# Will this change to a Trainium2 kernel pass its check?

The kernel runs 3 model parts in a row (loftr, citri, dsdec) on the 8 cores of one Trainium2 chip. It is written with Tile and Bass and kept as a source tree under src/, which a build step joins into one file. The check builds it, runs it in the instruction-level simulator with the race detector on, and compares the outputs with a reference. The source before the change passes.

## The change

~~~diff
--- a/src/citri/down.py
+++ b/src/citri/down.py
@@ -25,7 +25,6 @@
         if o == 0:
             stream.wait(nc.tensor, k, WDOWN)
             nc.tensor.wait_ge(k.small.bdown, 16)
-            nc.tensor.wait_ge(k.act, act)
             for i in range(8):
                 nc.tensor.matmul(out[i], a.brow[:, i // 4, i % 4 * 128:i % 4 * 128 + 128], a.pat[:], start=i == 0, stop=False, skip_group_check=True)
         elif o > 1:
--- a/src/citri/norm.py
+++ b/src/citri/norm.py
@@ -7,21 +7,19 @@
         engine.wait_ge(k.pe, pe - 2 + i)
         for src, b, c, m in conv.parts(a, i):
             copy(a.ub[:, b, c], src).then_inc(sem, 1)
-    n = u = n._replace(act=n.act + 4, dve=n.dve + 2)
-    n = fill(0, n)
-    nc.tensor.wait_ge(k.act, u.act)
-    nc.tensor.wait_ge(k.dve, u.dve)
-    n = norms.mean(k, n, a.ones10[:], 2, 128, [a.ub[:, b, :] for b in range(8)], a.mu2[:])
-    n = fill(1, n)
+    n = n._replace(act=n.act + 4, dve=n.dve + 2)
+    nc.tensor.wait_ge(k.act, n.act)
+    nc.tensor.wait_ge(k.dve, n.dve)
+    n = m = norms.mean(k, n, a.ones10[:], 2, 128, [a.ub[:, b, :] for b in range(8)], a.mu2[:])
+    n = fill(1, fill(0, n))
     spans = (slice(0, 3), slice(3, 6), slice(6, 8))
-    n = norms.center(k, n, [(src, a.c2[:, b, c], a.mu2[:, c], m) for i in range(3) for src, b, c, m in conv.parts(a, i)],
-                     [(a.c2[:, s, :], a.c2q[:, s, :], 2 * i + 2) for i, s in enumerate(spans)])
-    squares = n.act
+    n = c = norms.center(k, n, m.act, [(src, a.c2[:, b, cols], a.mu2[:, cols], count) for i in range(3) for src, b, cols, count in conv.parts(a, i)],
+                         [(a.c2[:, s, :], a.c2q[:, s, :], 2 * i + 2) for i, s in enumerate(spans)])
+    n = w = norms.weigh(k, n, a.c2, a.vc2, [(VEC["g_a"] + b, c.act - 2 + s // 3) for s, b in enumerate(ORDER)])
     n = fill(2, n)
-    n = norms.deviation(k, n, a.ones10[:], 3, 128, [(a.c2q[:, b, :], squares - 2 + b // 3) for b in range(8)], a.eps[:, 1:2], a.rs3[:])
-    act = n.act
+    n = d = norms.deviation(k, n, a.ones10[:], 3, 128, [(a.c2q[:, b, :], c.act - 2 + b // 3) for b in range(8)], a.eps[:, 1:2], a.rs3[:])
     n = fill(3, n)
-    return norms.scale(k, n, act, a.c2, a.rs3[:], a.h3, 128, a.vc2, [VEC["g_a"] + b for b in ORDER])
+    return norms.scale(k, n, d.act, w.dve, a.c2, a.rs3[:], a.h3, 128)
 def bias(k, n):
     k.nc.vector.wait_ge(k.act, n.act)
     bias = k.a.vc2[:, VEC["b_a"]:VEC["b_a"] + 8].rearrange("p (h q) -> p q h", h=2)
--- a/src/citri/up.py
+++ b/src/citri/up.py
@@ -13,7 +13,7 @@
         out = a.f32(o % 4)
         if o >= 4 or not own:
             nc.tensor.wait_ge(k.act, n.act + o - 3 if o >= 4 else free[o])
-        ready = [[(k.dve, dve - 7 + i), stream.landed(k, WUP + b // 4)] if own and o == 0 else [] for i, b in enumerate(ORDER)]
+        ready = [[(k.dve, dve - 1 + i // 4), stream.landed(k, WUP + b // 4)] if own and o == 0 else [] for i, b in enumerate(ORDER)]
         product(k, out[:, 0:width], ((block(a.wup, b, o), x[:, i, 0:width], *ready[i]) for i, b in enumerate(ORDER))).then_inc(k.pe, 1)
         if own:
             at = VEC["b_up"] + o
--- a/src/common/norms.py
+++ b/src/common/norms.py
@@ -7,15 +7,20 @@
     nc.scalar.wait_ge(k.pe, n.pe + 1)
     nc.scalar.copy(mu, out).then_inc(k.act, 1)
     return n._replace(pe=n.pe + 1, act=n.act + 1)
-def center(k, n, parts, squares):
+def center(k, n, act, parts, squares):
     nc = k.nc
-    nc.vector.wait_ge(k.act, n.act)
+    nc.vector.wait_ge(k.act, act)
     for src, out, mu, m in parts:
         nc.vector.tensor_tensor(out, src, spread(mu, 1, m), OP.subtract).then_inc(k.dve, 1)
     for src, out, after in squares:
         nc.scalar.wait_ge(k.dve, n.dve + after)
         nc.scalar.activation(out=out, in_=src, func=AF.Square).then_inc(k.act, 1)
     return n._replace(act=n.act + len(squares), dve=n.dve + len(parts))
+def weigh(k, n, c, vectors, blocks):
+    for b, (g, act) in enumerate(blocks):
+        k.nc.vector.wait_ge(k.act, act)
+        k.nc.vector.tensor_scalar(c[:, b, :], c[:, b, :], vectors[:, g:g + 1], None, OP.mult).then_inc(k.dve, 1)
+    return n._replace(dve=n.dve + len(blocks))
 def deviation(k, n, ones, bank, width, squares, eps, rstd):
     nc = k.nc
     out = k.a.f32(bank)[:, 0:width]
@@ -25,10 +30,11 @@
     nc.scalar.wait_ge(k.act, n.act + 1)
     nc.scalar.activation(out=rstd, in_=rstd, func=AF.Exp, scale=-0.5).then_inc(k.act, 1)
     return n._replace(pe=n.pe + 1, act=n.act + 2)
-def scale(k, n, act, c, rstd, out, width, vectors, gains):
-    nc = k.nc
-    nc.vector.wait_ge(k.act, act)
-    for b, g in enumerate(gains):
-        nc.vector.scalar_tensor_tensor(out[:, b, 0:width], c[:, b, :], vectors[:, g:g + 1], rstd, OP.mult, OP.mult).then_inc(k.dve, 1)
-    return n._replace(dve=n.dve + len(gains))
+def scale(k, n, act, dve, c, rstd, out, width):
+    m = c.shape[1] // 2
+    k.nc.vector.wait_ge(k.dve, dve)
+    k.nc.vector.wait_ge(k.act, act)
+    for s in (slice(0, m), slice(m, 2 * m)):
+        k.nc.vector.tensor_tensor(out[:, s, 0:width], c[:, s, :], spread(rstd, 1, m), OP.mult).then_inc(k.dve, 1)
+    return n._replace(dve=n.dve + 2)
 
--- a/src/dsdec/cache.py
+++ b/src/dsdec/cache.py
@@ -10,25 +10,26 @@
     k.nc.vector.tensor_copy(k.a.wukT[:].rearrange("p h c -> p (h c)"), k.a.bf(bank)).then_inc(k.dve, 1)
     return n._replace(dve=n.dve + 1)
 def turned(k, n, first, banks):
-    for i, (*pair, act, dve) in enumerate(banks):
+    for i, (*pair, one, two) in enumerate(banks):
         for h in range(2):
-            k.nc.tensor.wait_ge(*((k.dve, dve) if h else (k.act, act)))
+            k.nc.tensor.wait_ge(*(one, two)[h])
             if h == 0:
                 stream.wait(k.nc.tensor, k, LAT[first + i])
             cols = [slice(128 * (2 * h + c), 128 * (2 * h + c) + 128) for c in range(2)]
             transposes.turn(k, pair[h], ((k.a.lat[first + i][:, j, cols[c]], c * 512 + j * 128) for c in range(2) for j in range(4))).then_inc(k.pe, 1)
     return n._replace(pe=n.pe + 2 * len(banks))
-def copied(k, n, first, banks, pe, alone=False):
+def copied(k, n, first, banks, pe, alone=False, halves=(0, 1)):
     nc = k.nc
     act, dve = (nc.scalar, nc.scalar.copy, k.act), (nc.vector, nc.vector.tensor_copy, k.dve)
     for i, (*pair, _, _) in enumerate(banks):
-        for h, (engine, copy, sem) in enumerate((dve if alone else act, dve)):
+        for h in halves:
+            engine, copy, sem = (dve if alone else act, dve)[h]
             engine.wait_ge(k.pe, pe + 2 * i + h + 1)
             copy(k.a.latT[first + i][:, 2 * h:2 * h + 2, :].rearrange("p c s -> p (c s)"), k.a.bf(pair[h])).then_inc(sem, 1)
     m = len(banks)
-    return n._replace(act=n.act + (0 if alone else m), dve=n.dve + (2 * m if alone else m))
+    return n._replace(act=n.act + (0 if alone else m), dve=n.dve + (len(halves) * m if alone else m))
 def latents(k, n, first, banks):
-    banks = [(x, y, n.act + left, n.dve + left) for x, y, left in banks]
+    banks = [(x, y, (k.act, n.act + left), (k.dve, n.dve + left)) for x, y, left in banks]
     return copied(k, turned(k, n, first, banks), first, banks, n.pe)
 def rotary(k, n, banks):
     nc, a = k.nc, k.a
--- a/src/loftr/mlp.py
+++ b/src/loftr/mlp.py
@@ -14,14 +14,15 @@
     consts.warm(k, 1, 6)
     nc.tensor.wait_ge(k.act, n.act)
     nc.tensor.wait_ge(k.dve, n.dve)
-    n = norms.mean(k, n, a.ones5[:], 7, NP, [a.x1b[:, b, :] for b in range(4)], a.mu1[:])
+    n = m = norms.mean(k, n, a.ones5[:], 7, NP, [a.x1b[:, b, :] for b in range(4)], a.mu1[:])
     n = wait(n)
-    n = norms.center(k, n, [(half[h], a.c1[:, 2 * h:2 * h + 2, :], a.mu1[:], 2) for h in range(2)],
-                     [(a.c1[:, 2 * h:2 * h + 2, :], a.c1q[:, 2 * h:2 * h + 2, :], h + 1) for h in range(2)])
+    n = c = norms.center(k, n, m.act, [(half[h], a.c1[:, 2 * h:2 * h + 2, :], a.mu1[:], 2) for h in range(2)],
+                         [(a.c1[:, 2 * h:2 * h + 2, :], a.c1q[:, 2 * h:2 * h + 2, :], h + 1) for h in range(2)])
+    n = w = norms.weigh(k, n, a.c1, a.vc1, [(VEC["g_m"] + b, c.act - 1 + b // 2) for b in range(4)])
     n = filled(n)
-    n = norms.deviation(k, n, a.ones5[:], 0, NP, [(a.c1q[:, b, :], n.act - 1 + b // 2) for b in range(4)], a.eps[:, 0:1], a.rs2[:])
-    n = more(n)
-    return norms.scale(k, n, n.act, a.c1, a.rs2[:], a.h2, NP, a.vc1, [VEC["g_m"] + b for b in range(4)])
+    n = d = norms.deviation(k, n, a.ones5[:], 0, NP, [(a.c1q[:, b, :], c.act - 1 + b // 2) for b in range(4)], a.eps[:, 0:1], a.rs2[:])
+    n = more(n, m.act)
+    return norms.scale(k, n, d.act, w.dve, a.c1, a.rs2[:], a.h2, NP)
 def bias(k, n):
     k.nc.vector.wait_ge(k.act, n.act)
     k.nc.vector.tensor_copy(k.a.h2[:, :, NP:NP + 1], k.a.vc1[:, VEC["b_m"]:VEC["b_m"] + 4].unsqueeze(2)).then_inc(k.dve, 1)
@@ -33,7 +34,7 @@
         out = a.f32(1 + o % 4)
         if o >= 4:
             nc.tensor.wait_ge(k.act, n.act + o - 3)
-        product(k, out[:, 0:NP + 1], ((block(a.wmup, i, o), a.h2[:, i, :], *[(k.dve, n.dve - 3 + i)] * (o == 0)) for i in range(4))).then_inc(k.pe, 1)
+        product(k, out[:, 0:NP + 1], ((block(a.wmup, i, o), a.h2[:, i, :], *[(k.dve, n.dve - 1 + i // 2)] * (o == 0)) for i in range(4))).then_inc(k.pe, 1)
         at = VEC["b_mup"] + o
         nc.vector.wait_ge(k.pe, n.pe + o + 1)
         nc.vector.tensor_tensor(a.gb1[:, o:o + 1], out[:, NP:NP + 1], a.vc1[:, at:at + 1], OP.add).then_inc(k.dve, 1)
--- a/src/schedule.py
+++ b/src/schedule.py
@@ -75,10 +75,10 @@
         n = o = oproj.run(k, n, m.dve)
         n = mlp.bias(k, n)
         late = []
-        def more(n):
-            late.extend((n.pe, ((0, 7, n.act - 1, 0),)))
+        def more(n, act):
+            late.extend((n.pe, ((7, 0, (k.act, act), (k.act, n.act - 1)),)))
             return cache.turned(k, n, 1, late[1])
-        n = mlp.norm(k, n, *between(k, 0, (3, 4, 0, 0)), more)
+        n = mlp.norm(k, n, *between(k, 0, (3, 4, (k.act, 0), (k.act, 0))), more)
         n = mlp.up(k, n)
         n = cache.copied(k, n, 1, late[1], late[0], alone=True)
         vectors.vectors(k)
@@ -93,7 +93,7 @@
         c = n.pe
         n = norm2.bias(k, vectors.blank(k, n))
         k.nc.gpsimd.nop().then_inc(k.mark.begun, 1)
-        pe, one, two = [], ((4, 6, n.act + 5, 0),), []
+        pe, one, two = [], ((4, 6, (k.act, n.act + 5), (k.act, 0)),), []
         def fill(i, n):
             pe.append(n.pe)
             if i == 0:
@@ -101,8 +101,8 @@
             if i == 1:
                 return cache.turned(k, n, 2, one)
             if i == 2:
-                n = cache.copied(k, n, 2, one, pe[1], alone=True)
-                two.append((7, 4, 0, n.dve))
+                n = cache.copied(k, n, 2, one, pe[1], alone=True, halves=(0,))
+                two.append((7, 4, (k.act, 0), (k.dve, n.dve)))
                 return n
             k.nc.scalar.wait_ge(k.act, n.act)
             k.nc.scalar.nop().then_inc(k.mark.norm3, 1)
@@ -111,16 +111,16 @@
         n = norm2.run(k, n, c, fill)
         k.nc.vector.wait_ge(k.dve, n.dve)
         k.nc.vector.nop().then_inc(k.mark.h3, 1)
+        h3 = n.dve
+        n = cache.copied(k, n, 2, one, pe[1], alone=True, halves=(1,))
         k.nc.scalar.wait_ge(k.act, n.act)
         k.nc.scalar.nop().then_inc(k.mark.y0r, 1)
         close(k, n, "dense")
     k.tc.no_sync_barrier()
-    return n, pe[3], two
-def half(k, n, pe, two):
+    return n, h3, pe[3], two
+def half(k, n, dve, pe, two):
     with section(k, "pair", "01237", plan2.PAIR, ("gate", 3, "e2s psend", "45")):
         n = vectors.pad(k, n, k.a.wgate)
-        dve = n.dve
-        n = cache.copied(k, n, 3, two, pe)
         n = up.run(k, n, True, dve)
         n = vectors.gains(k, n, k.a.wq3, 0, 384, *(stream.landed(k, plan3.WQ + i) for i in range(stream.PIECES)))
         before = n.act
@@ -128,7 +128,7 @@
         stream.run(k, plan2.WSQ, [load2.squeeze(k), load3.keys(k), load2.excite(k)])
         load3.latent(k)
         n = up.run(k, n, False, free=[before - 3 + b for b in range(4)], between=down.rows(k, n, before))
-        n = n._replace(pe=n.pe + 1)
+        n = cache.copied(k, n._replace(pe=n.pe + 1), 3, two, pe)
         n = gate.sums(k, n, k.mark.gate)
         m, act = n, n.act
         n = down.partial(k, n, range(1), act)
~~~

## Review

The change reorders the latent copies and the pair section in src/schedule.py. What does src/schedule.py show in lines 1 to 80 about sections, banks and the order of phases?

~~~text
$ cat -n src/schedule.py | sed -n '1,80p'
1	from src.citri import conv, down, gate, pair, up
2	from src.citri import load as load2
3	from src.citri import norm as norm2
4	from src.citri import out as out2
5	from src.citri import plan as plan2
6	from src.common import consts, rows, stream
7	from src.common.kernel import START
8	from src.common.sections import close, section, solo
9	from src.dsdec import cache, context, final, latent, scores, vectors, weights
10	from src.dsdec import down as down3
11	from src.dsdec import load as load3
12	from src.dsdec import mlp as mlp3
13	from src.dsdec import oproj as oproj3
14	from src.dsdec import plan as plan3
15	from src.dsdec import query as query3
16	from src.loftr import kv, load, mlp, norm, oproj, out, query, state
17	from src.loftr import plan as plan1
18	def first(k):
19	    with section(k, "state", "01234567", plan1.STATE, ("state", 4, "ssend"), ("taps", 1, "vc2")):
20	        load.start(k)
21	        n = consts.fixed(k, START)
22	        n = kv.counts(k, state.blank(k, n))
23	        k.nc.tensor.wait_ge(k.dve, 1)
24	        consts.warm(k, 3, 38)
25	        n = g = norm.gains(k, n)
26	        consts.warm(k, 3, 8)
27	        n = s = norm.stats(k, n, 0)
28	        n = r = norm.rows(k, n, 0, s.act)
29	        consts.warm(k, 3, 24)
30	        n, ready = norm.blocks(k, n, 0, r.pe, g.act)
31	        n = load2.taps(k, n, k.mark.taps)
32	        n = s = norm.stats(k, n, 1)
33	        n = p = kv.first(k, n, 0, ready)
34	        n = u = norm.rows(k, n, 1, s.act)
35	        n = m = kv.low(k, n, 0, p.pe)
36	        n, ready = norm.blocks(k, n, 1, u.pe, g.act)
37	        n = e = kv.power(k, n, 0, m.dve)
38	        k.nc.tensor.wait_ge(k.pool, 3)
39	        n = p = kv.second(k, n, 0, ready)
40	        n = m = kv.low(k, n, 1, p.pe)
41	        n = kv.keys(k, n, 0, e.act)
42	        n = p = kv.first(k, n, 1)
43	        n = e = kv.power(k, n, 1, m.dve)
44	        n = kv.values(k, n, 0, p.pe)
45	        n = p = kv.second(k, n, 1)
46	        f = n
47	        n = kv.keys(k, n, 1, e.act)
48	        n = kv.values(k, n, 1, p.pe)
49	        consts.warm(k, 5, 4)
50	        kv.state(k, f, 0, k.mark.state)
51	        n = kv.state(k, n, 1, k.mark.state)
52	        n = query.project(k, n)
53	        n = consts.means(k, n)
54	        close(k, n, "state")
55	    return n
56	def between(k, b, bank):
57	    before = []
58	    def wait(n):
59	        before.append(n.pe)
60	        return cache.turned(k, n, b, (bank,))
61	    return wait, lambda n: cache.copied(k, n, b, (bank,), before[0], alone=True)
62	def second(k, n):
63	    a = k.a
64	    with section(k, "dense", "4567", plan1.DENSE + plan2.DENSE, ("begun", 1, "h3 y0r"), ("norm3", 1, "wup", "0123")):
65	        k.nc.sync.wait_ge(k.dve, n.dve - 3)
66	        up, rest = load.weights(k, "w_mup", "w_mdown")
67	        stream.run(k, plan1.WO, [*load.weights(k, "w_o"), load3.cache(k, 0), *stream.pieces(up), load3.cache(k, 1), *stream.pieces(rest)])
68	        n = conv.diagonals(k, n, range(8))
69	        n = down.begin(k, n)
70	        n = state.total(k, n)
71	        n = query.mix(k, n)
72	        m = n
73	        n = oproj.begin(k, n)
74	        n = load.columns(k, n)
75	        n = o = oproj.run(k, n, m.dve)
76	        n = mlp.bias(k, n)
77	        late = []
78	        def more(n):
79	            late.extend((n.pe, ((0, 7, n.act - 1, 0),)))
80	            return cache.turned(k, n, 1, late[1])
~~~

Lines 1 to 80 show the section dense on banks 4567 with mark begun releasing h3 y0r and norm3 releasing 0123; more still hands in the latent transposes there. What do lines 80 to 158 of src/schedule.py show of norm2, the end of the section and the pair section?

~~~text
$ cat -n src/schedule.py | sed -n '80,158p'
80	            return cache.turned(k, n, 1, late[1])
81	        n = mlp.norm(k, n, *between(k, 0, (3, 4, 0, 0)), more)
82	        n = mlp.up(k, n)
83	        n = cache.copied(k, n, 1, late[1], late[0], alone=True)
84	        vectors.vectors(k)
85	        n = vectors.turn(k, n)
86	        n = mlp.down(k, n)
87	        stream.run(k, plan2.WUP, [*load2.up(k), *(load3.cache(k, b) for b in range(2, 4))])
88	        stream.run(k, plan2.WDOWN, [load2.down(k, o.pe), *load3.queries(k)])
89	        down.bias(k)
90	        n, ready = conv.edges(k, n)
91	        n = load2.columns(k, vectors.columns(k, n, 2), 3)
92	        n = conv.run(k, n, ready)
93	        c = n.pe
94	        n = norm2.bias(k, vectors.blank(k, n))
95	        k.nc.gpsimd.nop().then_inc(k.mark.begun, 1)
96	        pe, one, two = [], ((4, 6, n.act + 5, 0),), []
97	        def fill(i, n):
98	            pe.append(n.pe)
99	            if i == 0:
100	                return out.copy(k, out.turn(k, n), n.pe + 2, (0,))
101	            if i == 1:
102	                return cache.turned(k, n, 2, one)
103	            if i == 2:
104	                n = cache.copied(k, n, 2, one, pe[1], alone=True)
105	                two.append((7, 4, 0, n.dve))
106	                return n
107	            k.nc.scalar.wait_ge(k.act, n.act)
108	            k.nc.scalar.nop().then_inc(k.mark.norm3, 1)
109	            k.nc.scalar.preload_act_table_set("gelu_apprx_tanh_and_others")
110	            return out.copy(k, cache.turned(k, n, 3, two), pe[0] + 2, (1, 2))
111	        n = norm2.run(k, n, c, fill)
112	        k.nc.vector.wait_ge(k.dve, n.dve)
113	        k.nc.vector.nop().then_inc(k.mark.h3, 1)
114	        k.nc.scalar.wait_ge(k.act, n.act)
115	        k.nc.scalar.nop().then_inc(k.mark.y0r, 1)
116	        close(k, n, "dense")
117	    k.tc.no_sync_barrier()
118	    return n, pe[3], two
119	def half(k, n, pe, two):
120	    with section(k, "pair", "01237", plan2.PAIR, ("gate", 3, "e2s psend", "45")):
121	        n = vectors.pad(k, n, k.a.wgate)
122	        dve = n.dve
123	        n = cache.copied(k, n, 3, two, pe)
124	        n = up.run(k, n, True, dve)
125	        n = vectors.gains(k, n, k.a.wq3, 0, 384, *(stream.landed(k, plan3.WQ + i) for i in range(stream.PIECES)))
126	        before = n.act
127	        stream.behind(k, 1)
128	        stream.run(k, plan2.WSQ, [load2.squeeze(k), load3.keys(k), load2.excite(k)])
129	        load3.latent(k)
130	        n = up.run(k, n, False, free=[before - 3 + b for b in range(4)], between=down.rows(k, n, before))
131	        n = n._replace(pe=n.pe + 1)
132	        n = gate.sums(k, n, k.mark.gate)
133	        m, act = n, n.act
134	        n = down.partial(k, n, range(1), act)
135	        n = gate.squeeze(k, n, k.mark.gate)
136	        n = vectors.gains(k, n, k.a.wkv, 0, 72, (k.small.latent, 16))
137	        n = down.partial(k, n, range(1, 8), act)
138	        close(k, n, "pair")
139	    return n
140	def third(k, n):
141	    a = k.a
142	    with section(k, "gate", "01234567", plan3.GATE, ("kvs", 1, "kvs"), ("qs", 2, "qs y1r")):
143	        stream.behind(k, 2)
144	        stream.run(k, plan3.LAT[4], load3.third(k))
145	        t = cache.turn_keys(k, n, 5)
146	        n = gate.excite(k, t, lambda n: cache.copy_keys(k, n, 5, t.pe))
147	        n = w = down.own(k, n, range(4))
148	        n = gate.forward(k, n)
149	        n = q = query3.project(k, n)
150	        n = query3.absorb(k, n, q, k.mark.qs, k.mark.kvs)
151	        n = down.gated(k, n, 0, w.pe)
152	        n = w = down.own(k, n, range(4, 8))
153	        k.nc.tensor.wait_ge(k.mark.qs, 2)
154	        k.nc.tensor.wait_ge(k.mark.kvs, 1)
155	        n = cache.rotary(k, n, (1, 2, 3))
156	        n = g = down.gated(k, n, 1, w.pe)
157	        n = cache.latents(k, n, 4, ((4, 0, 0), (5, 1, 0)))
158	        n = out2.turn(k, n, g.dve, k.mark.y1r)
~~~

Lines 62 to 80 of src/schedule.py gave the start of the dense section. The change alters waits of turned. What does src/dsdec/cache.py show as writers and readers of the latent tiles and their banks before the change?

~~~text
$ cat -n src/dsdec/cache.py | sed -n '1,70p'
1	from src.common import stream
2	from src.dsdec.plan import LAT, ROT, WUK
3	from src.common import transposes
4	def turn_keys(k, n, bank):
5	    stream.wait(k.nc.tensor, k, WUK)
6	    transposes.turn(k, bank, ((k.a.wuk[:, c, h, :], h * 512 + c * 128) for h in range(2) for c in range(4))).then_inc(k.pe, 1)
7	    return n._replace(pe=n.pe + 1)
8	def copy_keys(k, n, bank, pe):
9	    k.nc.vector.wait_ge(k.pe, pe)
10	    k.nc.vector.tensor_copy(k.a.wukT[:].rearrange("p h c -> p (h c)"), k.a.bf(bank)).then_inc(k.dve, 1)
11	    return n._replace(dve=n.dve + 1)
12	def turned(k, n, first, banks):
13	    for i, (*pair, act, dve) in enumerate(banks):
14	        for h in range(2):
15	            k.nc.tensor.wait_ge(*((k.dve, dve) if h else (k.act, act)))
16	            if h == 0:
17	                stream.wait(k.nc.tensor, k, LAT[first + i])
18	            cols = [slice(128 * (2 * h + c), 128 * (2 * h + c) + 128) for c in range(2)]
19	            transposes.turn(k, pair[h], ((k.a.lat[first + i][:, j, cols[c]], c * 512 + j * 128) for c in range(2) for j in range(4))).then_inc(k.pe, 1)
20	    return n._replace(pe=n.pe + 2 * len(banks))
21	def copied(k, n, first, banks, pe, alone=False):
22	    nc = k.nc
23	    act, dve = (nc.scalar, nc.scalar.copy, k.act), (nc.vector, nc.vector.tensor_copy, k.dve)
24	    for i, (*pair, _, _) in enumerate(banks):
25	        for h, (engine, copy, sem) in enumerate((dve if alone else act, dve)):
26	            engine.wait_ge(k.pe, pe + 2 * i + h + 1)
27	            copy(k.a.latT[first + i][:, 2 * h:2 * h + 2, :].rearrange("p c s -> p (c s)"), k.a.bf(pair[h])).then_inc(sem, 1)
28	    m = len(banks)
29	    return n._replace(act=n.act + (0 if alone else m), dve=n.dve + (2 * m if alone else m))
30	def latents(k, n, first, banks):
31	    banks = [(x, y, n.act + left, n.dve + left) for x, y, left in banks]
32	    return copied(k, turned(k, n, first, banks), first, banks, n.pe)
33	def rotary(k, n, banks):
34	    nc, a = k.nc, k.a
35	    stream.wait(nc.tensor, k, ROT)
36	    for i in range(3):
37	        bank = a.bf(banks[i])
38	        transposes.turn(k, banks[i], ((a.rot[:, 2 * i + b, j, :], b * 512 + j * 128) for b in range(2) for j in range(4))).then_inc(k.pe, 1)
39	        engine, copy, sem = ((nc.scalar, nc.scalar.copy, k.act) if i == 1 else (nc.vector, nc.vector.tensor_copy, k.dve))
40	        engine.wait_ge(k.pe, n.pe + i + 1)
41	        copy(a.rotT[:, 2 * i:2 * i + 2, :].rearrange("p b s -> p (b s)"), bank[0:64, :]).then_inc(sem, 1)
42	    return n._replace(pe=n.pe + 3, act=n.act + 1, dve=n.dve + 2)
~~~

The diff rewrites the LayerNorm helpers. What does src/common/norms.py show in full before the change, including the engine of each step and the return counts?

~~~text
$ cat -n src/common/norms.py | sed -n '1,40p'
1	from src.common.ops import AF, OP, spread
2	from src.common.gemm import product
3	def mean(k, n, ones, bank, width, rounded, mu):
4	    nc = k.nc
5	    out = k.a.f32(bank)[:, 0:width]
6	    product(k, out, ((ones, r) for r in rounded)).then_inc(k.pe, 1)
7	    nc.scalar.wait_ge(k.pe, n.pe + 1)
8	    nc.scalar.copy(mu, out).then_inc(k.act, 1)
9	    return n._replace(pe=n.pe + 1, act=n.act + 1)
10	def center(k, n, parts, squares):
11	    nc = k.nc
12	    nc.vector.wait_ge(k.act, n.act)
13	    for src, out, mu, m in parts:
14	        nc.vector.tensor_tensor(out, src, spread(mu, 1, m), OP.subtract).then_inc(k.dve, 1)
15	    for src, out, after in squares:
16	        nc.scalar.wait_ge(k.dve, n.dve + after)
17	        nc.scalar.activation(out=out, in_=src, func=AF.Square).then_inc(k.act, 1)
18	    return n._replace(act=n.act + len(squares), dve=n.dve + len(parts))
19	def deviation(k, n, ones, bank, width, squares, eps, rstd):
20	    nc = k.nc
21	    out = k.a.f32(bank)[:, 0:width]
22	    product(k, out, ((ones, s, (k.act, after)) for s, after in squares)).then_inc(k.pe, 1)
23	    nc.scalar.wait_ge(k.pe, n.pe + 1)
24	    nc.scalar.activation(out=rstd, in_=out, func=AF.Ln, bias=eps).then_inc(k.act, 1)
25	    nc.scalar.wait_ge(k.act, n.act + 1)
26	    nc.scalar.activation(out=rstd, in_=rstd, func=AF.Exp, scale=-0.5).then_inc(k.act, 1)
27	    return n._replace(pe=n.pe + 1, act=n.act + 2)
28	def scale(k, n, act, c, rstd, out, width, vectors, gains):
29	    nc = k.nc
30	    nc.vector.wait_ge(k.act, act)
31	    for b, g in enumerate(gains):
32	        nc.vector.scalar_tensor_tensor(out[:, b, 0:width], c[:, b, :], vectors[:, g:g + 1], rstd, OP.mult, OP.mult).then_inc(k.dve, 1)
33	    return n._replace(dve=n.dve + len(gains))
~~~

The diff rewrites the second norm. What does src/citri/norm.py show in full before the change, including the order of blocks, banks and waits?

~~~text
$ cat -n src/citri/norm.py | sed -n '1,40p'
1	from src.citri import conv
2	from src.citri.config import ORDER, VEC
3	from src.common import consts, norms
4	def run(k, n, pe, fill):
5	    nc, a = k.nc, k.a
6	    for i, (engine, copy, sem) in enumerate(((nc.scalar, nc.scalar.copy, k.act), (nc.vector, nc.vector.tensor_copy, k.dve), (nc.scalar, nc.scalar.copy, k.act))):
7	        engine.wait_ge(k.pe, pe - 2 + i)
8	        for src, b, c, m in conv.parts(a, i):
9	            copy(a.ub[:, b, c], src).then_inc(sem, 1)
10	    n = u = n._replace(act=n.act + 4, dve=n.dve + 2)
11	    n = fill(0, n)
12	    nc.tensor.wait_ge(k.act, u.act)
13	    nc.tensor.wait_ge(k.dve, u.dve)
14	    n = norms.mean(k, n, a.ones10[:], 2, 128, [a.ub[:, b, :] for b in range(8)], a.mu2[:])
15	    n = fill(1, n)
16	    spans = (slice(0, 3), slice(3, 6), slice(6, 8))
17	    n = norms.center(k, n, [(src, a.c2[:, b, c], a.mu2[:, c], m) for i in range(3) for src, b, c, m in conv.parts(a, i)],
18	                     [(a.c2[:, s, :], a.c2q[:, s, :], 2 * i + 2) for i, s in enumerate(spans)])
19	    squares = n.act
20	    n = fill(2, n)
21	    n = norms.deviation(k, n, a.ones10[:], 3, 128, [(a.c2q[:, b, :], squares - 2 + b // 3) for b in range(8)], a.eps[:, 1:2], a.rs3[:])
22	    act = n.act
23	    n = fill(3, n)
24	    return norms.scale(k, n, act, a.c2, a.rs3[:], a.h3, 128, a.vc2, [VEC["g_a"] + b for b in ORDER])
25	def bias(k, n):
26	    k.nc.vector.wait_ge(k.act, n.act)
27	    bias = k.a.vc2[:, VEC["b_a"]:VEC["b_a"] + 8].rearrange("p (h q) -> p q h", h=2)
28	    k.nc.vector.tensor_copy(k.a.h3[:, :, 128].rearrange("p (q h) -> p q h", h=2), bias).then_inc(k.dve, 1)
29	    return n._replace(dve=n.dve + 1)
~~~

The diff removes a wait from src/citri/down.py. What does src/citri/down.py show of the banks, waits and counts around it?

~~~text
$ cat -n src/citri/down.py | sed -n '1,70p'
1	from src.citri.config import NEXT, SUM, VEC
2	from src.citri.pair import HALF
3	from src.citri.plan import WDOWN
4	from src.common import stream
5	from src.common.gemm import block, product
6	from src.common.ops import AF, OP
7	W, BANK = 14, 5
8	def begin(k, n):
9	    a = k.a
10	    k.nc.gpsimd.memset(a.pat[:, 0:6], 1.0).then_inc(k.pool, 1)
11	    k.nc.gpsimd.memset(a.pat[:, 6:7], 128.0).then_inc(k.pool, 1)
12	    k.nc.gpsimd.memset(a.pat[:, 7:14], 0.0).then_inc(k.pool, 1)
13	    return n._replace(pool=n.pool + 3)
14	def bias(k):
15	    k.nc.sync.dma_start(out=k.a.brow[0:1, 0:2, :].rearrange("o i c -> o (i c)"), in_=k.ins["citri_b_down0"].rearrange("(o c) -> o c", o=1)).then_inc(k.small.bdown, 16)
16	def rows(k, n, act):
17	    nc, a = k.nc, k.a
18	    out = [a.f32(BANK)[:, o * W:o * W + W] for o in range(8)]
19	    def piece(i):
20	        nc.tensor.wait_ge(k.act, act + i + 1)
21	        for o in range(8):
22	            ins = nc.tensor.matmul(out[o], block(a.wdown, i, o), a.hid2[:, i, :, NEXT.start:SUM + 1:2], start=False, stop=i == 7, skip_group_check=True)
23	        return ins
24	    def between(o):
25	        if o == 0:
26	            stream.wait(nc.tensor, k, WDOWN)
27	            nc.tensor.wait_ge(k.small.bdown, 16)
28	            nc.tensor.wait_ge(k.act, act)
29	            for i in range(8):
30	                nc.tensor.matmul(out[i], a.brow[:, i // 4, i % 4 * 128:i % 4 * 128 + 128], a.pat[:], start=i == 0, stop=False, skip_group_check=True)
31	        elif o > 1:
32	            piece(o - 2)
33	        if o == 7:
34	            piece(6)
35	            piece(7).then_inc(k.pe, 1)
36	    return between
37	def partial(k, n, blocks, act):
38	    nc, a = k.nc, k.a
39	    for i, o in enumerate(blocks):
40	        out = a.f32(o % 4)[:, 0:128]
41	        if o >= 4:
42	            nc.tensor.wait_ge(k.act, act + o - 3)
43	        product(k, out, ((block(a.wdown, i, o), a.hid2[:, i, 1, 0:128]) for i in range(8))).then_inc(k.pe, 1)
44	        at = VEC["b_down"] + o
45	        bias = a.vc2[:, at:at + 1]
46	        (nc.scalar if o < 5 else nc.vector).wait_ge(k.pe, n.pe + i + 1)
47	        if o < 5:
48	            nc.scalar.activation(out=a.psend[:, o, :], in_=out, func=AF.Identity, bias=bias).then_inc(k.act, 1)
49	        else:
50	            nc.vector.tensor_scalar(a.psend[:, o, :], out, bias, None, OP.add).then_inc(k.dve, 1)
51	    late = sum(o >= 5 for o in blocks)
52	    return n._replace(pe=n.pe + len(blocks), act=n.act + len(blocks) - late, dve=n.dve + late)
53	def own(k, n, blocks):
54	    for o in blocks:
55	        out = k.a.f32(6 + o // 4)
56	        product(k, out[:, o % 4 * 128:o % 4 * 128 + 128], ((block(k.a.wdown, i, o), k.a.hid2[:, i, 0, 0:128]) for i in range(8)), start=o % 4 == 0, stop=False, shared=True)
57	        if o % 4 == 3:
58	            k.nc.tensor.wait_ge(k.pair.parts, HALF)
59	            k.nc.tensor.matmul(out[:], k.a.ident[:], k.a.precv[:, o - 3:o + 1, :], start=False, stop=True, skip_group_check=True).then_inc(k.pe, 1)
60	            n = n._replace(pe=n.pe + 1)
61	    return n
62	def gated(k, n, h, pe):
63	    a = k.a
64	    k.nc.vector.wait_ge(k.pe, pe)
65	    for o in range(4 * h, 4 * h + 4):
66	        src = a.f32(6 + h)[:, o % 4 * 128:o % 4 * 128 + 128]
67	        k.nc.vector.scalar_tensor_tensor(a.y1T[:, o, :], src, a.gl[:, 2, o:o + 1], a.y0o[:, o % 4, :], OP.mult, OP.add).then_inc(k.dve, 1)
68	    return n._replace(dve=n.dve + 4)
~~~

The diff changes the wait of the up product on the vector count. What does src/citri/up.py show of its banks, free counts and the two runs?

~~~text
$ cat -n src/citri/up.py | sed -n '1,60p'
1	from src.citri.config import ORDER, SUM, VEC
2	from src.citri.pair import HALF
3	from src.citri.plan import WUP
4	from src.common import stream
5	from src.common.gemm import block, product
6	from src.common.ops import AF, OP
7	def run(k, n, own, dve=0, free=(), between=None):
8	    nc, a = k.nc, k.a
9	    x, j, width = (a.h3, 0, 129) if own else (a.h3p, 1, 128)
10	    if not own:
11	        nc.tensor.wait_ge(k.pair.h3, HALF)
12	    for o in range(8):
13	        out = a.f32(o % 4)
14	        if o >= 4 or not own:
15	            nc.tensor.wait_ge(k.act, n.act + o - 3 if o >= 4 else free[o])
16	        ready = [[(k.dve, dve - 7 + i), stream.landed(k, WUP + b // 4)] if own and o == 0 else [] for i, b in enumerate(ORDER)]
17	        product(k, out[:, 0:width], ((block(a.wup, b, o), x[:, i, 0:width], *ready[i]) for i, b in enumerate(ORDER))).then_inc(k.pe, 1)
18	        if own:
19	            at = VEC["b_up"] + o
20	            nc.vector.wait_ge(k.pe, n.pe + o + 1)
21	            nc.vector.tensor_tensor(a.gb2[:, o:o + 1], out[:, 128:129], a.vc2[:, at:at + 1], OP.add).then_inc(k.dve, 1)
22	            nc.scalar.wait_ge(k.dve, n.dve + o + 1)
23	        nc.scalar.wait_ge(k.pe, n.pe + o + 1)
24	        with nc.allow_low_precision(reason="sums of 128 positions as operands of PE"):
25	            nc.scalar.activation(out=a.hid2[:, o, j, 0:128], in_=out[:, 0:128], func=AF.Gelu_apprx_tanh, bias=a.gb2[:, o:o + 1],
26	                                 accum_out=a.hid2[:, o, j, SUM:SUM + 1]).then_inc(k.act, 1)
27	        if between:
28	            between(o)
29	    return n._replace(pe=n.pe + 8, act=n.act + 8, dve=n.dve + (8 if own else 0))
~~~

The lines of src/citri/up.py show that the own run waits on k.dve from dve - 7 on and takes banks 0 to 3; the other files read showed the norm helpers and rows in bank 5. Hazards named: latent banks 4, 6 and 7 now read later, the fill order against banks 2 and 3, the lost bank 5 wait. Banks 4 and 5 of the pair section go with mark gate at 3. Copies of banks 7 and 4 now follow up.run. Which lines of src/citri/gate.py raise mark gate, and which banks does gate use?

~~~text
$ cat -n src/citri/gate.py | sed -n '1,70p'
1	from src.citri.config import NEXT, VEC
2	from src.citri.down import BANK, W
3	from src.citri.plan import WEX, WSQ
4	from src.common import exchange, stream
5	from src.common.ops import AF, AX, OP, spread
6	from src.common.gemm import product
7	ROWS, X, SQ = slice(0, 96), slice(96, 120), 120
8	def sums(k, n, mark):
9	    nc, a = k.nc, k.a
10	    y = a.f32(BANK)[:, 0:8 * W].rearrange("p (b j c) -> p b j c", b=8, j=2)
11	    nc.gpsimd.wait_ge(k.pool, n.pool)
12	    nc.gpsimd.tensor_copy(a.e2s[:, X].rearrange("p (b c) -> p b c", b=4), a.y0o[:, :, NEXT]).then_inc(mark, 1)
13	    nc.vector.wait_ge(k.pe, n.pe)
14	    with nc.allow_low_precision(reason="sums of all positions as operands of PE"):
15	        nc.vector.tensor_reduce(a.ysb[:], y[:, :, :, 6], AX.X, OP.add).then_inc(k.dve, 1)
16	    nc.vector.tensor_copy(a.e2s[:, ROWS].rearrange("p (b j c) -> p b j c", b=8, j=2), y[:, :, :, 0:6]).then_inc(mark, 1)
17	    return n._replace(dve=n.dve + 1)
18	def squeeze(k, n, mark):
19	    nc, a = k.nc, k.a
20	    stream.wait(nc.tensor, k, WSQ)
21	    nc.tensor.wait_ge(k.dve, n.dve)
22	    out = a.f32(4)[:, 0:1]
23	    product(k, out, ((a.wsq[:, i, :], a.ysb[:, i:i + 1]) for i in range(8))).then_inc(k.pe, 1)
24	    nc.vector.wait_ge(k.pe, n.pe + 1)
25	    nc.vector.tensor_copy(a.e2s[:, SQ:SQ + 1], out).then_inc(mark, 1)
26	    return n._replace(pe=n.pe + 1)
27	def gather(k):
28	    exchange.broadcast(k.tc, (k.a.e2r[:], k.a.e2s[:], exchange.GATHER))
29	def excite(k, n, more):
30	    nc, a = k.nc, k.a
31	    nc.vector.tensor_reduce(a.sq[:, 0:1], a.e2r[:, :, SQ], AX.X, OP.add).then_inc(k.dve, 1)
32	    nc.scalar.wait_ge(k.dve, n.dve + 1)
33	    nc.scalar.activation(out=a.sqb[:], in_=a.sq[:, 0:1], func=AF.Relu, scale=1 / 1024, bias=a.vc2[:, VEC["b_sq"]:VEC["b_sq"] + 1]).then_inc(k.act, 1)
34	    parts = a.e2r[:, :, ROWS].rearrange("p (q h) (b j c) -> p h j b q c", h=2, b=8, j=2)
35	    for h in range(2):
36	        out = a.x3f[:].rearrange("p b (q h c) -> p h b q c", q=4, h=2)[:, h]
37	        nc.vector.tensor_tensor(out, parts[:, h, 0], parts[:, 1 - h, 1], OP.add).then_inc(k.dve, 1)
38	    n, act = more(n._replace(act=n.act + 1, dve=n.dve + 3)), n.act + 1
39	    stream.wait(nc.tensor, k, WEX)
40	    nc.tensor.wait_ge(k.act, act)
41	    for o in range(8):
42	        ins = nc.tensor.matmul(a.f32(4)[:, o:o + 1], a.wex[:, o * 128:o * 128 + 128], a.sqb[:], start=True, stop=True)
43	    ins.then_inc(k.pe, 1)
44	    nc.vector.wait_ge(k.pe, n.pe + 1)
45	    nc.vector.tensor_tensor(a.gl[:, 1, :], a.f32(4)[:, 0:8], a.vc2[:, VEC["b_ex"]:VEC["b_ex"] + 8], OP.add).then_inc(k.dve, 1)
46	    nc.scalar.wait_ge(k.dve, n.dve + 1)
47	    nc.scalar.activation(out=a.gl[:, 1, :], in_=a.gl[:, 1, :], func=AF.Tanh, scale=0.5).then_inc(k.act, 1)
48	    nc.scalar.preload_act_table_set("natural_log_exp_and_others")
49	    nc.vector.wait_ge(k.act, n.act + 1)
50	    nc.vector.scalar_tensor_tensor(a.gl[:, 2, :], a.gl[:, 1, :], 1.0, a.gl[:, 0, :], OP.add, OP.mult).then_inc(k.dve, 1)
51	    return n._replace(pe=n.pe + 1, act=n.act + 1, dve=n.dve + 2)
52	def forward(k, n):
53	    nc, a = k.nc, k.a
54	    x = a.e2r[:, :, X].rearrange("p r (b c) -> p b r c", b=4)
55	    t = a.x3f[:].rearrange("p b (r c) -> p b r c", r=8)
56	    out = a.x3[:].rearrange("p b (r c) -> p b r c", r=8)
57	    nc.vector.wait_ge(k.dve, n.dve)
58	    nc.vector.tensor_tensor(a.x3f[:], a.x3f[:], spread(a.gl[:, 2, :], 2, 48), OP.mult).then_inc(k.dve, 1)
59	    nc.vector.wait_ge(k.dve, n.dve + 1)
60	    for h in range(2):
61	        nc.vector.tensor_tensor(out[:, 4 * h:4 * h + 4], t[:, 4 * h:4 * h + 4], x, OP.add).then_inc(k.dve, 1)
62	    return n._replace(dve=n.dve + 3)
~~~

Lines 19 to 26 of gate.py show that squeeze waits on k.dve at n.dve before its product into bank 4, so a DVE copy counted earlier precedes it. The mean now runs ahead of the first fill. Which banks, tiles and engines do out.turn and out.copy of src/loftr/out.py use?

~~~text
$ cat -n src/loftr/out.py | sed -n '1,50p'
1	from src.citri.config import OWN_IN
2	from src.common import transposes
3	C = (152, 32)
4	PIECES = ((OWN_IN[0], 4, 0, 0), (C, 5, 0, 0), (OWN_IN[1], 5, 512, 32))
5	def turn(k, n):
6	    for i, ((first, m), bank, at, _) in enumerate(PIECES):
7	        ins = transposes.turn(k, bank, ((k.a.y0c[:, b, first:first + m], at + b * 128) for b in range(4)))
8	        if i != 1:
9	            ins.then_inc(k.pe, 1)
10	    return n._replace(pe=n.pe + 2)
11	def copy(k, n, pe, pieces):
12	    for i in pieces:
13	        (_, m), bank, at, row = PIECES[i]
14	        k.nc.scalar.wait_ge(k.pe, pe - 1 + min(i, 1))
15	        k.nc.scalar.copy(k.a.y0r[row:row + m, min(i, 1), :], k.a.bf(bank)[:m, at:at + 512]).then_inc(k.act, 1)
16	    return n._replace(act=n.act + len(pieces))
17	def places(k, every):
18	    return [[(every[96 + 116 * r:212 + 116 * r, :], k.a.y0r[0:116, 0, :]), (every[12 * r:12 * r + 12, :], k.a.y0r[32:44, 1, :]),
19	             (every[1024 + 32 * r:1056 + 32 * r, :], k.a.y0r[0:32, 1, :])] for r in range(8)]
20	SPANS = ((12, 96), (212, 1024), (1056, 1280))
~~~

Lines 3 to 16 of src/loftr/out.py show turn writing banks 4 and 5 and an ACT copy of bank 4 counted on k.act; the mean copy now precedes it, so n.act + 5 in the bank 4 wait may count the wrong copy. The latent and output transposes go through one helper. Does src/common/transposes.py wait on anything of its own, or return a plain instruction?

~~~text
$ grep -rnE . src/common/transposes.py
1:def turn(k, bank, pieces):
2:    for src, at in pieces:
3:        n, m = src.shape
4:        ins = k.nc.tensor.transpose(k.a.bf(bank)[0:m, at:at + n], src, k.a.ident[0:n, 0:n])
5:    return ins
~~~

transposes.turn waits on nothing itself, and there are four ACT copies into ub in norm2.run. So the ACT copy of bank 4 would be n.act + 6, and turned waits n.act + 5. What does src/common/stream.py show of stream.wait, landed, behind and the queues that could still order them?

~~~text
$ grep -rnE . src/common/stream.py
1:from src.common.kernel import RING
2:def run(k, first, loads):
3:    sp = k.nc.sync
4:    for i, (out, src, credits) in enumerate(loads, first):
5:        if i >= RING:
6:            sp.wait_ge(k.ring[i % RING], 16 * (i // RING))
7:        for sem, value in credits:
8:            sp.wait_ge(sem, value)
9:        sp.dma_start(out=out, in_=src).then_inc(k.ring[i % RING], 16)
10:PIECES = 4
11:def pieces(load):
12:    out, src, credits = load
13:    m = out.shape[1] // PIECES
14:    return [(out[:, i * m:i * m + m], src[:, i * m:i * m + m], () if i else credits) for i in range(PIECES)]
15:def landed(k, i):
16:    return k.ring[i % RING], 16 * (i // RING + 1)
17:def wait(engine, k, i, count=1):
18:    for j in range(count):
19:        engine.wait_ge(*landed(k, i + j))
20:def release(k):
21:    k.tc.no_sync_barrier()
22:    k.nc.gpsimd.nop().then_inc(k.go, 1)
23:    k.tc.no_sync_barrier()
24:def behind(k, i):
25:    k.nc.sync.wait_ge(k.go, i)
~~~

stream.py shows DMA loads queued on SP with optional credits, a landing wait on k.ring, and behind waiting on k.go. A credit on the load of the third latent tile could order the copy of bank 4. What credits do the loads in src/dsdec/load.py carry?

~~~text
$ grep -rnE 'def |credit|\(\)|k\.(act|dve|pe|pool|mark)|lat\b|return' src/dsdec/load.py
2:def cache(k, b):
3:    return k.a.lat[b][:], k.ins["dsdec_lat_past"][b].rearrange("(p j) c -> p j c", p=128), ()
4:def columns_of(k, tile, name):
5:    return tile[:, :, 0:352], k.ins["dsdec_w_" + name].rearrange("(b p) c -> p b c", p=128), ()
6:def values(k, b):
7:    return k.a.wuv[b][:], k.ins["dsdec_w_uv"].rearrange("(b p) h e -> p b (h e)", p=128)[:, b], ()
8:def keys(k):
9:    return k.a.wuk[:], k.ins["dsdec_w_uk"].rearrange("(b p) h e -> p b h e", p=128), ()
10:def rotary(k):
11:    return k.a.rot[:], k.ins["dsdec_rot_past"].rearrange("b (p j) c -> p b j c", p=128), ()
12:def queries(k):
13:    return stream.pieces((k.a.wq3[:], k.ins["dsdec_w_q"].rearrange("(b p) c -> p b c", p=128), ()))
14:def latent(k):
16:def third(k):
17:    return [*(cache(k, b) for b in range(4, 6)), rotary(k), values(k, 0)]
18:def fourth(k):
19:    return [*(values(k, b) for b in range(1, 4)), (k.a.wo3[:], k.ins["dsdec_w_o"].rearrange("(b p) c -> p b c", p=128), ()), *stream.pieces(columns_of(k, k.a.wgate, "gate")), *stream.pieces(columns_of(k, k.a.wupg, "up"))]
20:def sixth(k):
23:    return [*((t[:, :, o, :], w[128 * o:128 * o + 128], ()) for o in range(2)), (t[0:96, :, 2, :], w[256:352], ())]
~~~

The loads of src/dsdec/load.py lines 2 and 3 carry no credit for a latent tile. The bank 4 hazard: the lines read put the ACT copy of out.copy at n.act + 6, while turned still waits for n.act + 5. Does the check report that pair of accesses as a data race?

## Verdict

1. The change moves norms.mean ahead of fill(0), shifts the latent copies and splits the gain from norms.scale.
2. Bank 4: out.turn (out.py 3-10) writes it on PE, and out.copy piece 0 (lines 11-16) reads it on ACT. cache.turned then writes lat2 into bank 4 after a wait on k.act.
3. Before: norm.run has four ACT copies (n.act + 4), fill(0) adds the y0r copy (n.act + 5), then mean adds mu2. The wait for n.act + 5 covered the reader.
4. Now mu2 is n.act + 5 and the y0r copy n.act + 6. schedule.py line 96 keeps n.act + 5. LAT[2] is a DMA landing without credits (dsdec/load.py 3), transposes.turn waits on nothing, so PE may overwrite bank 4 under the ACT read. This fires.
5. Closed: bank 7 in more waits for m.act and bank 0 for the Ln. weigh waits for the squares, scale for w.dve.
6. Closed: squeeze waits for n.dve, which counts the moved copy of bank 4 (gate.py 21). Bank 5 loses a wait, but free[0] = before - 3 comes earlier on PE and covers the ACT copies from bank 5.
7. Rounding of c1 and c2 was not worked through and weighs less. The race on bank 4 weighs most.

Forecast: data race.

## The check

~~~text
tile_stack_loftr_citri_dsdec.py: 49 modules, 1736 lines
E   concourse.bass_interp.WorkerRaceCondition: Worker process crashed during simulation: 1 (exit code 1), 2 (exit code 1), 3 (exit code 1), 4 (exit code 1), 5 (exit code 1), 6 (exit code 1), 7 (exit code 1), 8 (exit code 1)
E   Worker 1 raised bass_rust.PsumBankConflict: PSUM bank conflict (core 0): PE WRITE(bank4) and the earlier Activation READ(bank4) both use PSUM bank 4, partitions 0-31, and nothing orders them: the earlier instruction is Activation instruction #57 and engine PE is only synchronized with Activation instructions through #56. Two engines may not access one 2048-byte PSUM bank within the same 32-partition quadrant at the same time, reads included and whether or not their bytes overlap (here partitions 0-115 on Activation and 0-127 on PE): the bank is one single-ported RAM per partition and the hardware does not arbitrate. On trn2 the NEFF runs to completion and NRT reports TRAINIUM_NC_ERROR_TYPE_PSUM_COLLISION (NRT_EXEC_COMPLETED_WITH_ERR, code 1004), a colliding read can return corrupted data and a colliding Activation or DVE write is mostly dropped; measured for every pairing of a PE write, an Activation read or write and a DVE read or write in one block, clean across quadrants and across banks. Order the two with a semaphore wait, or put them on different banks. (neuron-cc's schedul
E   Prior Instruction I-1094 : ACT TensorCopy wait:S[at_pe]>=46 out=[dt.bfloat16@timed_kernel/y0r_173_set:[[1024, 116], [1, 512]]] in=[dt.bfloat16@bank4_set:[[1024, 116], [1, 512]]]  update:S[at_act]++1 layer=timed_kernel
E   Current Instruction I-1097 :  PE Matmult wait:S[ring6]>=32 out=[dt.bfloat16@bank4_set:[[1024, 128], [1, 128]]] in=[dt.bfloat16@timed_kernel/ident_94_set:[[128, 128], [1, 128]], dt.bfloat16@timed_kernel/lat2_236_set:[[2048, 128], [1, 128]]] start_tensor_calc=True stop_tensor_calc=True is_transpose=True tile_size=(128, 128) tile_position=(0, 0)  layer=timed_kernel
E   Prior READ AP: PhysicalAccessPattern(ap=[[1024, 116], [1, 512]], offset=0, dtype=dt.bfloat16, dynamic_ap_info=None, memref='bank4', memsetref='bank4_set', shape_register=None, bass_ap=None)
E   Current WRITE AP: PhysicalAccessPattern(ap=[[1024, 128], [1, 128]], offset=0, dtype=dt.bfloat16, dynamic_ap_info=None, memref='bank4', memsetref='bank4_set', shape_register=None, bass_ap=None)
E   Prior Instruction Traceback:
E     File "test_sim_stack_loftr_citri_dsdec.py", line 1161, in test_tile_stack_loftr_citri_dsdec
E       _rtest()
E     File "test_sim_stack_loftr_citri_dsdec.py", line 867, in test_tile_stack_loftr_citri_dsdec
E       _ret = tile_stack_loftr_citri_dsdec_kernel(tc, ins, outs)
E     File "src/main.py:9, in tile_stack_loftr_citri_dsdec_kernel
E       schedule__run(common_kernel__Kernel(tc, ins, outs))
E     File "src/schedule.py:203, in schedule__run
E       n, *two = schedule__second(k, n)
E     File "src/schedule.py:111, in schedule__second
E       n = citri_norm__run(k, n, c, fill)
E     File "src/citri/norm.py:14, in citri_norm__run
E       n = fill(1, fill(0, n))
E     File "src/schedule.py:100, in fill
E       return loftr_out__copy(k, loftr_out__turn(k, n), n.pe + 2, (0,))
E     File "src/loftr/out.py:15, in loftr_out__copy
E       k.nc.scalar.copy(k.a.y0r[row:row + m, min(i, 1), :], k.a.bf(bank)[:m, at:at + 512]).then_inc(k.act, 1)
E   Current Instruction Traceback:
E     File "test_sim_stack_loftr_citri_dsdec.py", line 1161, in test_tile_stack_loftr_citri_dsdec
E       _rtest()
E     File "test_sim_stack_loftr_citri_dsdec.py", line 867, in test_tile_stack_loftr_citri_dsdec
E       _ret = tile_stack_loftr_citri_dsdec_kernel(tc, ins, outs)
E     File "src/main.py:9, in tile_stack_loftr_citri_dsdec_kernel
E       schedule__run(common_kernel__Kernel(tc, ins, outs))
E     File "src/schedule.py:203, in schedule__run
E       n, *two = schedule__second(k, n)
E     File "src/schedule.py:111, in schedule__second
E       n = citri_norm__run(k, n, c, fill)
E     File "src/citri/norm.py:14, in citri_norm__run
E       n = fill(1, fill(0, n))
E     File "src/schedule.py:102, in fill
E       return dsdec_cache__turned(k, n, 2, one)
E     File "src/dsdec/cache.py:19, in dsdec_cache__turned
E       common_transposes__turn(k, pair[h], ((k.a.lat[first + i][:, j, cols[c]], c * 512 + j * 128) for c in range(2) for j in range(4))).then_inc(k.pe, 1)
E     File "src/common/transposes.py:4, in common_transposes__turn
E       ins = k.nc.tensor.transpose(k.a.bf(bank)[0:m, at:at + n], src, k.a.ident[0:n, 0:n])
E   (The other workers' errors are in this exception's `raised`, and on stderr.)
1 failed
~~~

## Finding the cause

The check answered yes: it reports a PSUM bank conflict on bank 4 between the ACT read of out.copy and the PE write of cache.turned, and names ACT instructions 57 and 56. With the wait raised by one, does PE stay behind that read, and does the whole check pass?

The message names the PE transpose of lat2 into bank 4 (cache.py line 19, from fill(1)) against the ACT copy of bank 4 into y0r (out.py line 15, from fill(0)), ordered through ACT instruction 56 of 57. In schedule.py the tuple one makes PE wait for k.act at n.act + 5. norm.run raises k.act four times with its copies into ub. Before the change, fill(0) came next, so the fifth increment was the y0r copy. The line of the change that moves norms.mean ahead of fill(1, fill(0, n)) makes the mu2 copy the fifth increment and the y0r copy the sixth: 4 + 1 + 1 = 6. The wait kept its 5, so PE passes after mu2.

~~~diff
--- a/src/schedule.py
+++ b/src/schedule.py
@@ -93,7 +93,7 @@
         c = n.pe
         n = norm2.bias(k, vectors.blank(k, n))
         k.nc.gpsimd.nop().then_inc(k.mark.begun, 1)
-        pe, one, two = [], ((4, 6, (k.act, n.act + 5), (k.act, 0)),), []
+        pe, one, two = [], ((4, 6, (k.act, n.act + 6), (k.act, 0)),), []
         def fill(i, n):
             pe.append(n.pe)
             if i == 0:
~~~

The check likely passes: the wait for n.act + 6 puts the y0r copy before the transposes into bank 4. That copy waits for PE transposes that stand earlier on PE, so no cycle arises. The remaining doubt is the rounding of the scaled c1 and c2 in BF.

~~~text
tile_stack_loftr_citri_dsdec.py: 49 modules, 1736 lines
Relative error of output 0 in the simulator: 2.839e-03
Relative error of output 1 in the simulator: 3.354e-03
Relative error of output 2 in the simulator: 4.728e-03
1 passed
~~~

## Why

The change made src/citri/norm.py run norms.mean before fill(0). On k.act, the four copies into ub are therefore followed by the copy into mu2 and then by the copy from bank 4 into y0r (src/loftr/out.py, line 15), which moves from fifth to sixth increment. The tuple one in src/schedule.py still had PE wait for n.act + 5 before transposing lat2 into bank 4. The check reported a PsumBankConflict there: the read was Activation instruction #57, and PE was synchronized only through #56. Changing that one number to n.act + 6 made the check pass.

In these versions, the wait on k.act before the lat2 transposes into bank 4 held where its count equalled the y0r copy's own place, fifth before the change and sixth after the fix, and failed where it stopped one short.

Read before the verdict: src/schedule.py:1-80, src/schedule.py:80-158, src/dsdec/cache.py:1-70, src/common/norms.py:1-40, src/citri/norm.py:1-40, src/citri/down.py:1-70, src/citri/up.py:1-60, src/citri/gate.py:1-70, src/loftr/out.py:1-50.
